# Will this change to a Trainium2 kernel pass its check?

The kernel runs 3 model parts in a row (pe, gru, lumina) on the 8 cores of one Trainium2 chip. It is written with Tile and Bass and kept as a source tree under src/, which a build step joins into one file. The check builds it, runs it in the instruction-level simulator with the race detector on, and compares the outputs with a reference. The source before the change passes.

## The change

~~~diff
--- a/src/common/banks.py
+++ b/src/common/banks.py
@@ -6,11 +6,10 @@
     ("pair", (4, 5), "start", "qkv", ("tile",)),
     ("v", (6,), "start", "qkv", ()),
     ("spare", (7,), "start", "qkv", ()),
-    ("max", (0, 1, 2), "att", "att", ()),
-    ("max_first", (1, 2, 3, 4), "att", "att", ("max",)),
-    ("score", (3, 4, 5), "att", "att", ("max_first",)),
+    ("max", (0, 2, 1, 3), "att", "att", ()),
+    ("score", (4, 5), "att", "att", ()),
     ("out", (6, 7), "att", "att", ()),
-    ("own", (1, 2), "att", "att", ("max", "max_first")),
+    ("own", (1, 2), "att", "att", ("max",)),
     ("mod", (0,), "att", "att", ("max",)),
     ("wo", (0, 1, 2, 3), "wo", "wo", ()),
     ("norm_b", (0, 1), "wo", "wo", ("wo",)),
--- a/src/common/softmax.py
+++ b/src/common/softmax.py
@@ -8,28 +8,22 @@
         if u >= len(self.banks):
             k.pe.after(*self.read[u - len(self.banks)])
         return u, self.banks[u % len(self.banks)]
-def max_unit(k, ring, q, keys, k0, n, out):
-    nc = k.nc
+def max_pair(k, ring, heads, out):
+    nc, n = k.nc, heads[0][1].shape[1]
     u, bank = ring.take(k)
-    ps = k.sb.bank(bank, -(-n // 512))
-    for at in range(0, n, 512):
-        m = min(512, n - at)
-        inst = nc.tensor.matmul(ps[:, at : at + m], lhsT=q, rhs=keys[:, k0 + at : k0 + at + m], start=True, stop=True)
+    for h, (q, keys) in enumerate(heads):
+        inst = nc.tensor.matmul(k.sb.bank(bank + h)[:, 0:n], lhsT=q, rhs=keys, start=True, stop=True)
     ring.written[u] = k.pe.mark(inst)
     k.dve.after(k.pe, ring.written[u])
-    ring.read[u] = (k.dve, k.dve.mark(nc.vector.reduce_max(out=out, in_=ps[:, 0:n], axis=AXIS.X)))
-def max_rows(k, m, mark, count, ring, q_row, copier):
+    scores = k.sb.bank(bank, 2).rearrange("p (h n) -> p h n", h=2)[:, :, 0:n]
+    ring.read[u] = (k.dve, k.dve.mark(nc.vector.reduce_max(out=out, in_=scores, axis=AXIS.X)))
+def max_rows(k, m, mark, ps, q_row, copier):
     nc = k.nc
-    u, bank = ring.take(k)
-    ps = k.sb.bank(bank)[64:65, 0 : count * P]
     k.pe.after(k.dve, mark)
-    for i in range(count):
+    for i in range(m.shape[1]):
         inst = nc.tensor.matmul(ps[:, i * P : (i + 1) * P], lhsT=m[:, i : i + 1], rhs=k.sb.k_minus[:, :], start=True, stop=True)
-    ring.written[u] = k.pe.mark(inst)
-    copier.after(k.pe, ring.written[u])
-    copy = nc.scalar.copy if copier is k.act else nc.vector.tensor_copy
-    ring.read[u] = (copier, copier.mark(copy(q_row, ps)))
-    return ring.read[u][1]
+    copier.after(k.pe, k.pe.mark(inst))
+    return copier.mark((nc.scalar.copy if copier is k.act else nc.vector.tensor_copy)(q_row, ps))
 def score_unit(k, ring, q, keys, n, scale, probs, probs_free):
     nc = k.nc
     u, bank = ring.take(k)
--- a/src/lumina/attention.py
+++ b/src/lumina/attention.py
@@ -15,8 +15,9 @@
         maxima[h] = k.dve.mark(nc.vector.reduce_max(out=sb.l_m2[:, 2 * h : 2 * h + 2], in_=ps.rearrange("p (t n) -> p t n", t=TILES), axis=AXIS.X))
     ring = softmax.Pass(BANKS_ROW)
     for h in range(HEADS):
-        copier = (k.act, k.act, k.dve)[h]
-        rows[h] = copier, softmax.max_rows(k, sb.l_m2[:, 2 * h : 2 * h + 2], maxima[h], TILES, ring, sb.l_qa[64:65, h], copier)
+        copier, (u, bank) = (k.act, k.act, k.dve)[h], ring.take(k)
+        row = sb.bank(bank)[64:65, 0 : TILES * P]
+        rows[h] = ring.read[u] = copier, softmax.max_rows(k, sb.l_m2[:, 2 * h : 2 * h + 2], maxima[h], row, sb.l_qa[64:65, h], copier)
     for h in range(HEADS):
         ps = sb.bank(BANKS_SCORE[h])
         k.pe.after(*rows[h])
--- a/src/pe/attention.py
+++ b/src/pe/attention.py
@@ -1,49 +1,52 @@
 from src.common import banks, softmax
 from src.common.names import AXIS, P
 from src.pe.config import CHUNKS, ORDER, SCALE, TILES
-PIECES = ((0, 512), (512, 768))
-BANKS_NARROW, BANKS_WIDE, BANKS_FIRST = banks.of("max")[:1], banks.of("max")[1:2], banks.of("max_first")[::2]
-BANKS_SCORE, BANKS_OUT, BANKS_EARLY = banks.of("score"), banks.of("out"), banks.of("tile")[:2]
+PIECES = ((0, 512), (512, 512), (1024, 256))
+BANKS_MAX, BANKS_SCORE, BANKS_OUT = banks.of("max")[:2], banks.of("score"), banks.of("out")
 JOBS = [(j, h) for j in range(len(CHUNKS)) for h in range(2)]
-WAIT, SPARE = 0, 15
-EARLY = 1
+SPARE = 24
 LATER = (1, 3)
+ROWS, ROW = (slice(0, 64), slice(64, 128)), (64, 0)
 class State:
     def __init__(self, k, p):
-        self.p = p
-        self.narrow, self.wide, self.wide_first = (softmax.Pass(slots) for slots in (BANKS_NARROW, BANKS_WIDE, BANKS_FIRST))
-        self.score_ring, self.early_ring = softmax.Pass(BANKS_SCORE), softmax.Pass(BANKS_EARLY)
+        self.p, self.ring, self.score_ring = p, softmax.Pass(BANKS_MAX), softmax.Pass(BANKS_SCORE)
         self.rows, self.scored, self.weighed, self.inverse, self.divided = {}, {}, {}, {}, {}
-        self.first, self.maxes, row = [], [], None
-        for i, job in enumerate(JOBS):
-            first, second, finish = max_units(k, self, job, i < EARLY)
-            self.first += first if i < EARLY else []
-            units = second if i < EARLY else [unit for pair in zip(first, second) for unit in pair]
-            at = 0 if i == 1 else 2
-            self.maxes += [*units[:at], *([row] if row else []), *units[at:]]
-            row = finish
-        self.maxes += [lambda: None, row]
+        self.first, self.maxes, self.combined, self.turned, rows = [], [], 0, 0, None
+        for j in range(len(CHUNKS)):
+            units, finish = max_units(k, self, j)
+            if j == 0:
+                self.first, self.maxes = units[::3], [*(unit for i, unit in enumerate(units) if i % 3), finish]
+            else:
+                self.maxes += [*units[:2], *([rows] if rows else []), *units[2:]]
+                rows = finish
+        self.maxes += [lambda: None, rows]
     def early(self, k, count):
         for _ in range(count):
             self.first.pop(0)()
-def max_units(k, s, job, early):
+def max_units(k, s, j):
     sb, nc = k.sb, k.nc
-    j, h = job
     _, _, t0, n, _, _ = CHUNKS[j]
     tiles = n // P
-    m, marks = sb.pe_m1[:, h, 0:tiles], []
+    m, marks = sb.pe_m1[:, :, 0:tiles], []
     def unit(t, i):
         k0, width = PIECES[i]
         if (t, i) == (0, 0):
             s.p.turns[ORDER.index(j), 0].hold(k.pe)
-        ring = ((s.early_ring if early else s.narrow), (s.wide if s.score_ring.count else s.wide_first))[i]
-        softmax.max_unit(k, ring, sb.pe_qa[:, h, t0 + t * P : t0 + (t + 1) * P], sb.pe_ka[:, h], k0, width, sb.pe_m2[:, h, t, i : i + 1])
-        if (t, i) == (tiles - 1, 1):
-            k.dve.after(*ring.read[ring.count - 1])
-            marks.append(k.dve.mark(nc.vector.reduce_max(out=m, in_=sb.pe_m2[:, h, 0:tiles], axis=AXIS.X)))
+            k.dve.after(k.dve, s.combined)
+        at = t0 + t * P
+        softmax.max_pair(k, s.ring, [(sb.pe_qa[ROWS[h], h, at : at + P], sb.pe_ka[ROWS[h], h, k0 : k0 + width]) for h in range(2)], sb.pe_m2[:, :, t, i])
+        if (t, i) == (tiles - 1, len(PIECES) - 1):
+            k.dve.after(*s.ring.read[s.ring.count - 1])
+            k.dve.after(k.pe, s.turned)
+            s.combined = k.dve.mark(nc.vector.reduce_max(out=m, in_=sb.pe_m2[:, :, 0:tiles], axis=AXIS.X))
+            marks.append(s.combined)
     def finish():
-        s.rows[job] = k.act, softmax.max_rows(k, m, marks[0], tiles, s.narrow, sb.pe_qa[64:65, h, t0 : t0 + n], k.act)
-    return [lambda t=t: unit(t, 0) for t in range(tiles)], [lambda t=t: unit(t, 1) for t in range(tiles)], finish
+        u, bank = s.ring.take(k)
+        for h, row in enumerate(ROW):
+            ps = sb.bank(bank + h)[row : row + 1, 0:n]
+            s.rows[j, h] = s.ring.read[u] = k.act, softmax.max_rows(k, m[:, h], marks[0], ps, sb.pe_qa[row : row + 1, h, t0 : t0 + n], k.act)
+        s.turned = k.pe.n
+    return [lambda t=t, i=i: unit(t, i) for t in range(tiles) for i in range(len(PIECES))], finish
 def units_of(job):
     tiles = 512 // CHUNKS[job[0]][3]
     return [(job, t, tiles) for t in range(0, TILES, tiles)]
@@ -89,22 +92,20 @@
     for which in range(2):
         p.turns[1, which].hold(k.pe)
     k.pe.after(k.pool, p.blank)
-    for pair in n.copied.values():
+    for pair in (*n.copied.values(), p.raw[1, 0], p.raw[2, 1]):
         k.pe.after(*pair)
     return State(k, p)
 def run(k, p, s, behind_projections, after_maxes):
     for n in (0, 2):
         p.turns[n, 1].hold(k.pe)
-    for n, which in ((1, 0), (2, 1)):
-        k.pe.after(*p.raw[n, which])
-    k.pe.after(*s.early_ring.read[s.early_ring.count - 1])
     maxes = s.maxes
     units = [unit for job in JOBS for unit in units_of(job)]
     later, last = {}, []
     for call in p.beside:
         maxes.pop(0)()
         call()
-    k.pe.after(*s.wide_first.read[s.wide_first.count - 1])
+    for turn in p.turns.values():
+        turn.hold(k.pe)
     beside = len(maxes)
     for i in range(len(units) + 2 + LATER[-1]):
         if i < len(units):
@@ -114,7 +115,7 @@
         if i == len(p.late):
             p.vectors()
             behind_projections()
-        while maxes and len(maxes) > beside - (i + 1 - WAIT) * beside / (len(units) - SPARE - WAIT):
+        while maxes and len(maxes) > beside - (i + 1) * beside / (len(units) - SPARE):
             maxes.pop(0)()
             if not maxes:
                 last = after_maxes()
--- a/src/pe/first.py
+++ b/src/pe/first.py
@@ -8,8 +8,8 @@
 BANKS_TILE = banks.of("tile")[:2], banks.of("tile")[2:3], banks.of("tile")[3:]
 def blank(k, i):
     sb, j, h = k.sb, i // 2 % 2, i % 2
-    cols = slice(640 * j, 640 * j + 640)
-    part, value = ((sb.pe_qa[64:128, h, cols], 0.0), (sb.pe_ka[64:128, h, cols], 1.0), (sb.pe_va[:, 5 * h : 5 * h + 5, 64:192], 1.0))[i // 4]
+    cols, rows = slice(640 * j, 640 * j + 640), attention.ROWS[1 - h]
+    part, value = ((sb.pe_qa[rows, h, cols], 0.0), (sb.pe_ka[rows, h, cols], 1.0), (sb.pe_va[:, 5 * h : 5 * h + 5, 64:192], 1.0))[i // 4]
     k.pool.after(k.pool, k.pool.n)
     return k.pool.chain(k.nc.gpsimd.memset(part, value))
 def gathered(table, cols):
@@ -139,7 +139,7 @@
     consts.load_minus(k, loads.minus)
     vectors.load_late(k, loads.late)
     p = f.p
-    part = project.product(k, p, 1, V, k.dve, 4)
+    part = [*project.product(k, p, 1, V, None, 4), *project.product(k, p, 2, Q, None, 4, project.BANKS_PRODUCT[V], lambda: p.raw[1, V])]
     part[0]()
     part[1]()
     f.summed(2, K, k.act)
@@ -147,10 +147,8 @@
     for i in (2, 3):
         s.early(k, 1)
         part[i]()
-    calls = lambda which, bank, free: project.product(k, p, 2, which, None, 4, bank, free)
-    part = calls(Q, project.BANKS_PRODUCT[V], lambda: p.raw[1, V])
     f.turn_values(0, 0, (k.act, f.tables[2]))
-    for i in range(2):
+    for i in (4, 5):
         s.early(k, 1)
         part[i]()
     f.turn_values(1, 256, (k.act, f.tables[2]))
@@ -164,9 +162,10 @@
         f.angled(2, Q)
         f.turn_values(2, 0, p.values[1])
         f.values(2, k.act)
-    part = (*part[2:], *calls(V, project.BANK_SPARE, lambda: p.values[1]))
-    p.beside = (part[0], lambda: [part[1](), part[2]()], part[3], part[4], part[5])
-    p.late = (lambda: None, last_values, lambda: None, queries)
+    part += project.product(k, p, 2, V, None, 4, project.BANK_SPARE, lambda: p.values[1])
+    none = lambda: None
+    p.beside = (*part[6:12], none, last_values, queries)
+    p.late = ()
     p.vectors = f.vectors
     return p, s
 
--- a/src/pe/layer.py
+++ b/src/pe/layer.py
@@ -37,9 +37,11 @@
         for key, out, in_ in down:
             k.stream.push(key, out, in_, marks)
     def after_maxes():
-        own.append(output.Own(k, loads.own, s.wide.read[s.wide.count - 1]))
+        free = s.ring.read[s.ring.count - 2], s.ring.read[s.ring.count - 1]
+        own.append(output.Own(k, loads.own, free))
         def column(j):
-            k.pe.after(*s.narrow.read[s.narrow.count - 1])
+            for pair in free:
+                k.pe.after(*pair)
             k.mod = mod.columns(k, k.silu, (j,))
         calls = [*(lambda j=j: column(j) for j in range(9)), lambda: own.append(mod.keep(k, k.mod))]
         for i, call in enumerate(own[0].calls()):
--- a/src/pe/output.py
+++ b/src/pe/output.py
@@ -7,22 +7,25 @@
     def __init__(self, k, batch, free):
         self.k = k
         batch.done(k.pe)
-        k.pe.after(*free)
+        for pair in free:
+            k.pe.after(*pair)
     def calls(self):
         return [lambda i=i: self.quarter(i) for i in range(4)]
     def quarter(self, i):
         k, nc, sb, half = self.k, self.k.nc, self.k.sb, i // 2
         ps = sb.bank_bf(BANKS_OWN[half])[:, 0 : 4 * OWN].rearrange("p (k t) -> p k t", k=4)
         for c in (2 * i, 2 * i + 1):
-            out = ps[:, c % 4, 0:P].rearrange("p (i b) -> p i b", i=8)
-            nc.tensor.transpose(out, sb.pe_xo[:, 0, c * P : (c + 1) * P], sb.k_ident.rearrange("p (b i) -> p i b", i=8))
+            nc.tensor.transpose(ps[:, c % 4, 0:P], sb.pe_xo[:, 0, c * P : (c + 1) * P], sb.k_ident[:, :])
             inst = nc.tensor.transpose(ps[:, c % 4, P:OWN], sb.pe_xo[:, 1, c * P : (c + 1) * P], sb.k_ident[:, 0:32])
         if i % 2:
             k.dve.after(k.pe, k.pe.mark(inst))
             k.dve.after(k.pool, k.cols)
             rows = slice(4 * half, 4 * half + 4)
-            bias = sb.v_bols[:, rows].unsqueeze(2).broadcast_to([P, 4, OWN])
-            self.mark = k.dve.mark(nc.vector.tensor_tensor(out=sb.pe_x2e[:, rows], in0=ps, in1=bias, op=ALU.add))
+            x, wide = sb.pe_x2e[:, rows], sb.v_bols[:, rows].unsqueeze(2)
+            by_block = x[:, :, A].rearrange("p k (i b) -> p k i b", b=16)
+            bias = wide.unsqueeze(3).broadcast_to([P, 4, 8, 16])
+            nc.vector.tensor_tensor(out=by_block, in0=ps[:, :, A].rearrange("p k (b i) -> p k i b", i=8), in1=bias, op=ALU.add)
+            self.mark = k.dve.mark(nc.vector.tensor_tensor(out=x[:, :, B], in0=ps[:, :, B], in1=wide.broadcast_to([P, 4, OWN - P]), op=ALU.add))
 def first_tokens(k, x_mark):
     nc, sb = k.nc, k.sb
     for j in range(2):
--- a/src/pe/plan.py
+++ b/src/pe/plan.py
@@ -33,7 +33,7 @@
     ("pe_angn2", A0 + 53248, (P, 2, 2, 32), BF, "start", "qkv"),
     ("pe_PT0", A0, (P, 10, 512), BF, "att", "att"),
     ("pe_PT1", A0 + 10240, (P, 10, 512), BF, "att", "att"),
-    ("pe_m2", A0 + 20480, (P, 2, 4, 2), F32, "att", "att"),
+    ("pe_m2", A0 + 20480, (P, 2, 4, 3), F32, "att", "att"),
     ("pe_m1", A0 + 20608, (P, 2, 4), BF, "att", "att"),
     ("pe_ln", A0 + 20672, (P, 512), F32, "att", "att"),
     ("pe_rl", A0 + 22720, (P, 512), F32, "att", "att"),
--- a/src/pe/project.py
+++ b/src/pe/project.py
@@ -71,7 +71,7 @@
     dst, before = (sb.pe_qa, sb.pe_ka)[which], s.turns.get((n - 1, which))
     if before:
         before.hold(k.pe)
-    outs = [(slice(64 * h, 64 * h + 64), dst[0:64, h, t0 : t0 + cols], line) for h in range(2)]
+    outs = [(slice(64 * h, 64 * h + 64), dst[64 * h : 64 * h + 64, h, t0 : t0 + cols], line) for h in range(2)]
     bank = BANKS_TURN[which] if bank is None else bank
     s.turns[n, which] = rope.add(k, s.read[n, which][1], bank, cols, sb.pe_t1[:, which, 0:cols], sb.pe_t2[:, which, 0:cols], outs)
 def turn_values(k, s, n, at, free):
~~~

## Review

This read asks how State and max_units in src/pe/attention.py order the maxima and the rows before the change.

~~~text
$ cat -n src/pe/attention.py | sed -n '1,80p'
1	from src.common import banks, softmax
2	from src.common.names import AXIS, P
3	from src.pe.config import CHUNKS, ORDER, SCALE, TILES
4	PIECES = ((0, 512), (512, 768))
5	BANKS_NARROW, BANKS_WIDE, BANKS_FIRST = banks.of("max")[:1], banks.of("max")[1:2], banks.of("max_first")[::2]
6	BANKS_SCORE, BANKS_OUT, BANKS_EARLY = banks.of("score"), banks.of("out"), banks.of("tile")[:2]
7	JOBS = [(j, h) for j in range(len(CHUNKS)) for h in range(2)]
8	WAIT, SPARE = 0, 15
9	EARLY = 1
10	LATER = (1, 3)
11	class State:
12	    def __init__(self, k, p):
13	        self.p = p
14	        self.narrow, self.wide, self.wide_first = (softmax.Pass(slots) for slots in (BANKS_NARROW, BANKS_WIDE, BANKS_FIRST))
15	        self.score_ring, self.early_ring = softmax.Pass(BANKS_SCORE), softmax.Pass(BANKS_EARLY)
16	        self.rows, self.scored, self.weighed, self.inverse, self.divided = {}, {}, {}, {}, {}
17	        self.first, self.maxes, row = [], [], None
18	        for i, job in enumerate(JOBS):
19	            first, second, finish = max_units(k, self, job, i < EARLY)
20	            self.first += first if i < EARLY else []
21	            units = second if i < EARLY else [unit for pair in zip(first, second) for unit in pair]
22	            at = 0 if i == 1 else 2
23	            self.maxes += [*units[:at], *([row] if row else []), *units[at:]]
24	            row = finish
25	        self.maxes += [lambda: None, row]
26	    def early(self, k, count):
27	        for _ in range(count):
28	            self.first.pop(0)()
29	def max_units(k, s, job, early):
30	    sb, nc = k.sb, k.nc
31	    j, h = job
32	    _, _, t0, n, _, _ = CHUNKS[j]
33	    tiles = n // P
34	    m, marks = sb.pe_m1[:, h, 0:tiles], []
35	    def unit(t, i):
36	        k0, width = PIECES[i]
37	        if (t, i) == (0, 0):
38	            s.p.turns[ORDER.index(j), 0].hold(k.pe)
39	        ring = ((s.early_ring if early else s.narrow), (s.wide if s.score_ring.count else s.wide_first))[i]
40	        softmax.max_unit(k, ring, sb.pe_qa[:, h, t0 + t * P : t0 + (t + 1) * P], sb.pe_ka[:, h], k0, width, sb.pe_m2[:, h, t, i : i + 1])
41	        if (t, i) == (tiles - 1, 1):
42	            k.dve.after(*ring.read[ring.count - 1])
43	            marks.append(k.dve.mark(nc.vector.reduce_max(out=m, in_=sb.pe_m2[:, h, 0:tiles], axis=AXIS.X)))
44	    def finish():
45	        s.rows[job] = k.act, softmax.max_rows(k, m, marks[0], tiles, s.narrow, sb.pe_qa[64:65, h, t0 : t0 + n], k.act)
46	    return [lambda t=t: unit(t, 0) for t in range(tiles)], [lambda t=t: unit(t, 1) for t in range(tiles)], finish
47	def units_of(job):
48	    tiles = 512 // CHUNKS[job[0]][3]
49	    return [(job, t, tiles) for t in range(0, TILES, tiles)]
50	def score(k, s, job, t, tiles):
51	    sb, (j, h) = k.sb, job
52	    _, _, t0, n, _, _ = CHUNKS[j]
53	    probs = (sb.pe_PT0, sb.pe_PT1)[h]
54	    if t == 0:
55	        k.pe.after(*s.rows[job])
56	    free = (k.pe, s.weighed.get((j - 1, h, t + tiles - 1)))
57	    keys = [sb.pe_ka[:, h, u * P : (u + 1) * P] for u in range(t, t + tiles)]
58	    s.scored[job, t] = softmax.score_unit(k, s.score_ring, sb.pe_qa[:, h, t0 : t0 + n], keys, n, SCALE, probs[:, t : t + tiles, 0:n], free)
59	def value(k, s, job, t, tiles):
60	    sb, (j, h) = k.sb, job
61	    n = CHUNKS[j][3]
62	    probs = (sb.pe_PT0, sb.pe_PT1)[h]
63	    if t == 0:
64	        k.pe.after(k.dve, s.divided.get((j - 1, h)))
65	    for u in range(t, t + tiles):
66	        s.weighed[j, h, u] = softmax.value_unit(k, sb.bank(BANKS_OUT[h])[:, 0:n], sb.pe_va[:, u, h * P : h * P + P], probs[:, u, 0:n], s.scored[job, t], u == 0, u == TILES - 1)
67	def invert(k, s, job):
68	    sb, (j, h) = k.sb, job
69	    n = CHUNKS[j][3]
70	    mine, sums = softmax.halves(h == 1)
71	    k.act.after(k.pe, s.weighed[j, h, TILES - 1])
72	    k.act.after(k.dve, s.divided.get((j - 1, h)))
73	    k.act.chain(softmax.log(k, sb.pe_ln[mine, 0:n], sb.bank(BANKS_OUT[h])[sums, 0:n]))
74	    s.inverse[job] = k.act.mark(softmax.inverse(k, sb.pe_rl[mine, 0:n], sb.pe_ln[mine, 0:n]))
75	def divide(k, s, job):
76	    sb, (j, h) = k.sb, job
77	    _, _, _, n, each, own = CHUNKS[j]
78	    mine = softmax.halves(h == 1)[0]
79	    src = sb.bank(BANKS_OUT[h])[mine, 0:n].rearrange("p (c w) -> p c w", w=each)
80	    rec = sb.pe_rl[mine, 0:n].rearrange("p (c w) -> p c w", w=each)
~~~

The same file continues past line 80. This read asks which waits begin and run hold on the tensor engine, and in what order maxima, scores and weighted sums are issued.

~~~text
$ cat -n src/pe/attention.py | sed -n '81,132p'
81	    k.dve.after(k.act, s.inverse[job])
82	    s.divided[job] = k.dve.mark(k.nc.vector.tensor_mul(sb.pe_mix[mine, :, own : own + each], src, rec))
83	    if h == 1:
84	        k.pool.after(k.dve, s.divided[job])
85	        k.x.scatter(f"mix{j}", sb.pe_mixall[:, :, own : own + each], sb.pe_mix[:, :, own : own + each])
86	        if j < 2:
87	            k.x.arrived(k.pool, f"mix{j}")
88	def begin(k, p, n):
89	    for which in range(2):
90	        p.turns[1, which].hold(k.pe)
91	    k.pe.after(k.pool, p.blank)
92	    for pair in n.copied.values():
93	        k.pe.after(*pair)
94	    return State(k, p)
95	def run(k, p, s, behind_projections, after_maxes):
96	    for n in (0, 2):
97	        p.turns[n, 1].hold(k.pe)
98	    for n, which in ((1, 0), (2, 1)):
99	        k.pe.after(*p.raw[n, which])
100	    k.pe.after(*s.early_ring.read[s.early_ring.count - 1])
101	    maxes = s.maxes
102	    units = [unit for job in JOBS for unit in units_of(job)]
103	    later, last = {}, []
104	    for call in p.beside:
105	        maxes.pop(0)()
106	        call()
107	    k.pe.after(*s.wide_first.read[s.wide_first.count - 1])
108	    beside = len(maxes)
109	    for i in range(len(units) + 2 + LATER[-1]):
110	        if i < len(units):
111	            score(k, s, *units[i])
112	        if i < len(p.late):
113	            p.late[i]()
114	        if i == len(p.late):
115	            p.vectors()
116	            behind_projections()
117	        while maxes and len(maxes) > beside - (i + 1 - WAIT) * beside / (len(units) - SPARE - WAIT):
118	            maxes.pop(0)()
119	            if not maxes:
120	                last = after_maxes()
121	        if last:
122	            last.pop(0)()
123	        if 2 <= i < len(units) + 2:
124	            job, t, tiles = units[i - 2]
125	            k.pe.after(*p.values[(1, 1, 1, 1, 2, 2, 2, 2, 0, 0)[t]])
126	            value(k, s, job, t, tiles)
127	            if t + tiles == TILES:
128	                later[i + LATER[0]] = lambda job=job: invert(k, s, job)
129	                later[i + LATER[1]] = lambda job=job: divide(k, s, job)
130	        if i in later:
131	            later[i]()
132	    return s
~~~

src/pe/attention.py lines 88 to 131 showed that the old run waits for the early ring, for p.raw and for the keys' turns 0 and 2 before the maxima. This read asks what softmax.Pass, score_unit and value_unit wait for and record per bank.

~~~text
$ cat -n src/common/softmax.py | sed -n '1,52p'
1	from src.common.names import ACT, AXIS, P
2	class Pass:
3	    def __init__(self, banks):
4	        self.banks, self.count, self.written, self.read = banks, 0, {}, {}
5	    def take(self, k):
6	        u = self.count
7	        self.count += 1
8	        if u >= len(self.banks):
9	            k.pe.after(*self.read[u - len(self.banks)])
10	        return u, self.banks[u % len(self.banks)]
11	def max_unit(k, ring, q, keys, k0, n, out):
12	    nc = k.nc
13	    u, bank = ring.take(k)
14	    ps = k.sb.bank(bank, -(-n // 512))
15	    for at in range(0, n, 512):
16	        m = min(512, n - at)
17	        inst = nc.tensor.matmul(ps[:, at : at + m], lhsT=q, rhs=keys[:, k0 + at : k0 + at + m], start=True, stop=True)
18	    ring.written[u] = k.pe.mark(inst)
19	    k.dve.after(k.pe, ring.written[u])
20	    ring.read[u] = (k.dve, k.dve.mark(nc.vector.reduce_max(out=out, in_=ps[:, 0:n], axis=AXIS.X)))
21	def max_rows(k, m, mark, count, ring, q_row, copier):
22	    nc = k.nc
23	    u, bank = ring.take(k)
24	    ps = k.sb.bank(bank)[64:65, 0 : count * P]
25	    k.pe.after(k.dve, mark)
26	    for i in range(count):
27	        inst = nc.tensor.matmul(ps[:, i * P : (i + 1) * P], lhsT=m[:, i : i + 1], rhs=k.sb.k_minus[:, :], start=True, stop=True)
28	    ring.written[u] = k.pe.mark(inst)
29	    copier.after(k.pe, ring.written[u])
30	    copy = nc.scalar.copy if copier is k.act else nc.vector.tensor_copy
31	    ring.read[u] = (copier, copier.mark(copy(q_row, ps)))
32	    return ring.read[u][1]
33	def score_unit(k, ring, q, keys, n, scale, probs, probs_free):
34	    nc = k.nc
35	    u, bank = ring.take(k)
36	    ps = k.sb.bank(bank)[:, 0 : len(keys) * n].rearrange("p (t n) -> p t n", n=n)
37	    for t, tile in enumerate(keys):
38	        inst = nc.tensor.matmul(ps[:, t], lhsT=tile, rhs=q, start=True, stop=True)
39	    ring.written[u] = k.pe.mark(inst)
40	    k.act.after(k.pe, ring.written[u])
41	    k.act.after(*probs_free)
42	    ring.read[u] = (k.act, k.act.mark(nc.scalar.activation(out=probs, in_=ps, func=ACT.Exp, scale=scale)))
43	    return ring.read[u][1]
44	def value_unit(k, out, values, probs, probs_mark, first, last):
45	    k.pe.after(k.act, probs_mark)
46	    return k.pe.mark(k.nc.tensor.matmul(out, lhsT=values, rhs=probs, start=first, stop=last))
47	def halves(odd):
48	    return (slice(64, 128), slice(0, 64)) if odd else (slice(0, 64), slice(64, 128))
49	def log(k, out, sums):
50	    return k.nc.scalar.activation(out=out, in_=sums, func=ACT.Ln)
51	def inverse(k, out, logs):
52	    return k.nc.scalar.activation(out=out, in_=logs, func=ACT.Exp, scale=-1.0)
~~~

src/pe/attention.py lines 5 and 6 took its banks from src/common/banks.py by name. This read asks how the names max, score, tile, pair and spare map to banks and how the overlap tuple is checked.

~~~text
$ cat -n src/common/banks.py | sed -n '1,67p'
1	from src.common.stages import STAGES
2	ROWS = (
3	    ("tile", (0, 1, 4, 5), "start", "qkv", ()),
4	    ("q", (2,), "start", "qkv", ()),
5	    ("k", (3,), "start", "qkv", ()),
6	    ("pair", (4, 5), "start", "qkv", ("tile",)),
7	    ("v", (6,), "start", "qkv", ()),
8	    ("spare", (7,), "start", "qkv", ()),
9	    ("max", (0, 1, 2), "att", "att", ()),
10	    ("max_first", (1, 2, 3, 4), "att", "att", ("max",)),
11	    ("score", (3, 4, 5), "att", "att", ("max_first",)),
12	    ("out", (6, 7), "att", "att", ()),
13	    ("own", (1, 2), "att", "att", ("max", "max_first")),
14	    ("mod", (0,), "att", "att", ("max",)),
15	    ("wo", (0, 1, 2, 3), "wo", "wo", ()),
16	    ("norm_b", (0, 1), "wo", "wo", ("wo",)),
17	    ("wo_b", (6,), "wo", "wo", ()),
18	    ("norm", (4, 5), "wo", "wo", ()),
19	    ("warm_wo", (3,), "wo", "wo", ("wo",)),
20	    ("up", (0, 1, 2, 3, 6, 7, 4, 5), "up", "up", ()),
21	    ("down", (0, 1, 2, 3), "down", "down", ()),
22	    ("rows0", (4, 7), "gru_out", "gru_out", ()),
23	    ("gate_rx", (0, 1), "gru", "gru", ()),
24	    ("gate_z", (2, 3), "gru", "gru", ()),
25	    ("gate_h", (4,), "gru", "gru", ()),
26	    ("state", (5, 6), "down", "gru", ()),
27	    ("warm_gru", (7,), "gru", "gru", ()),
28	    ("shift", (7, 3), "gru", "gru", ("gate_z", "warm_gru")),
29	    ("angles", (1,), "gru", "gru", ("gate_rx",)),
30	    ("late", (1, 3), "gru", "gru_out", ("gate_rx", "gate_z", "shift", "angles")),
31	    ("norm_x", (0, 2), "gru_out", "l_in", ()),
32	    ("rows1_late", (5,), "gru_out", "l_in", ()),
33	    ("down_last", (5,), "l_in", "l_in", ("rows1_late",)),
34	    ("warm_in", (3,), "l_in", "l_in", ()),
35	    ("pack", (0, 1, 2), "l_qkv", "l_qkv", ()),
36	    ("mean", (3, 4), "l_qkv", "l_qkv", ()),
37	    ("rows0_last", (5,), "l_qkv", "l_qkv", ()),
38	    ("l_v", (6, 7), "l_qkv", "l_qkv", ()),
39	    ("l_score", (0, 1, 2), "l_att", "l_att", ()),
40	    ("l_max", (3, 4, 5), "l_att", "l_att", ()),
41	    ("l_out", (3, 4, 5), "l_att", "l_att", ("l_max",)),
42	    ("l_row", (6, 7), "l_att", "l_att", ()),
43	    ("warm_att", (7,), "l_att", "l_att", ("l_row",)),
44	    ("early", (7,), "l_att", "l_att", ("l_row", "warm_att")),
45	    ("part", (0, 1, 2, 6), "l_wo", "l_wo", ()),
46	    ("sum", (7, 0), "l_wo", "l_wo", ("part",)),
47	    ("rows1_early", (2,), "l_wo", "l_wo", ("part",)),
48	    ("l_norm", (3, 4), "l_wo", "l_wo", ()),
49	    ("warm_wo2", (5,), "l_wo", "l_wo", ()),
50	    ("gate", (0, 2), "l_ff", "l_ff", ()),
51	    ("gated", (1, 6), "l_ff", "l_ff", ()),
52	    ("part2", (3, 4, 5, 7), "l_down", "l_down", ()),
53	    ("sum2", (0, 6), "l_down", "l_down", ()),
54	    ("rows2", (1, 2), "l_down", "l_down", ()),
55	)
56	def checked(rows):
57	    stage, table = STAGES.index, {}
58	    for i, (name, banks, first, last, _) in enumerate(rows):
59	        for other, others, a, b, _ in rows[:i]:
60	            meet = stage(first) <= stage(b) and stage(a) <= stage(last) and set(banks) & set(others)
61	            assert not meet or other in rows[i][4], (other, name)
62	        table[name] = banks
63	    return table
64	TABLE = checked(ROWS)
65	def of(name):
66	    banks = TABLE[name]
67	    return banks[0] if len(banks) == 1 else banks
~~~

src/pe/attention.py used p.turns, p.raw, p.beside and p.late; the change to src/pe/first.py redefines the last two. This read asks how the first phase writes the tables, the blank rows and the projections.

~~~text
$ cat -n src/pe/first.py | sed -n '1,80p'
1	from src.common import banks, consts, rope, tables, vectors
2	from src.common.warm import warm
3	from src.lumina import mod
4	from src.pe import attention, norm, project
5	from src.pe.config import CHUNKS, GATHERED, LOCAL, ORDER, by_block
6	from src.pe.project import K, Q, V
7	IDLE = (4, 2, 1)
8	BANKS_TILE = banks.of("tile")[:2], banks.of("tile")[2:3], banks.of("tile")[3:]
9	def blank(k, i):
10	    sb, j, h = k.sb, i // 2 % 2, i % 2
11	    cols = slice(640 * j, 640 * j + 640)
12	    part, value = ((sb.pe_qa[64:128, h, cols], 0.0), (sb.pe_ka[64:128, h, cols], 1.0), (sb.pe_va[:, 5 * h : 5 * h + 5, 64:192], 1.0))[i // 4]
13	    k.pool.after(k.pool, k.pool.n)
14	    return k.pool.chain(k.nc.gpsimd.memset(part, value))
15	def gathered(table, cols):
16	    src, out = cols.rearrange("p (t i c h) -> p i c h t", t=8, i=8, c=8), []
17	    for i in GATHERED:
18	        first, blocks, at, n, _, _ = CHUNKS[i]
19	        dst = table[:, at : at + n].rearrange("p (c i h t) -> p i c h t", c=8, i=blocks, t=8)
20	        out.append((dst, src[:, first : first + blocks]))
21	    return out
22	class First:
23	    def __init__(self, k, loads):
24	        self.k, self.loads, self.n, self.p = k, loads, norm.Norm(), project.Chunks()
25	        self.angles, self.fold, self.make, self.tables = rope.Tables(k.sb.pe_angx, project.BANK_SPARE), project.Fold(), {}, {}
26	    def sums(self, t, *halves):
27	        norm.sums(self.k, self.n, t, self.loads.x[t], halves)
28	    def root(self, t):
29	        norm.root(self.k, self.n, t)
30	    def blank(self, *parts):
31	        for i in parts:
32	            self.p.blank = blank(self.k, i)
33	    def scale(self, t):
34	        norm.scale(self.k, self.n, t)
35	    def turn(self, t):
36	        norm.turn(self.k, self.n, t, BANKS_TILE[t], project.BANK_SPARE, IDLE[t])
37	    def send(self):
38	        norm.send(self.k, self.n, BANKS_TILE[norm.OWN])
39	    def keep(self, t):
40	        norm.keep(self.k, self.n, t, BANKS_TILE[t])
41	    def early(self):
42	        self.vector = vectors.turn_early(self.k, self.loads.early, project.BANKS_PRODUCT[V])
43	    def bias(self):
44	        project.fold_bias(self.k, self.fold, self.loads.qkv, self.vector)
45	    def gain(self):
46	        project.fold_gain(self.k, self.fold, self.vector)
47	    def ready(self, n):
48	        for pair in self.fold.scaled:
49	            self.k.pe.after(*pair)
50	        norm.ready(self.k, self.n, self.k.pe, ORDER[n])
51	    def product(self, n, which, line=None):
52	        for part in project.product(self.k, self.p, n, which, line):
53	            part()
54	    def turn_values(self, n, at, free):
55	        project.turn_values(self.k, self.p, n, at, free)
56	    def values(self, n, line):
57	        project.values(self.k, self.p, n, line)
58	    def spread(self, *which):
59	        sb, c = self.k.sb, CHUNKS[LOCAL]
60	        tables = (sb.pe_cosT, sb.pe_sinT)
61	        self.loads.angles.done(self.k.pool)
62	        if which:
63	            jobs = [(sb.pe_angn[:, a], lambda cols, a=a: gathered(tables[a], cols)) for a in which]
64	        else:
65	            jobs = [(sb.pe_angn2[:, a], lambda cols, a=a: [(by_block(tables[a], c), cols.rearrange("p (i c b) -> p i c b", c=8, b=16))]) for a in range(2)]
66	        self.make[which] = self.angles.spread(self.k, jobs)
67	    def table(self, *which):
68	        mark = self.make[which]()
69	        for n in (1, 2) if which else (0,):
70	            self.tables[n] = mark
71	    def angled(self, n, which):
72	        project.angled(self.k, self.p, n, self.tables[n], which)
73	    def summed(self, n, which, line, bank=None):
74	        project.summed(self.k, self.p, n, which, line, bank)
75	    def vectors(self):
76	        k = self.k
77	        self.p.turns[2, Q].hold(k.pe)
78	        k.cols = vectors.turn(k, self.loads.late, project.BANK_SPARE)
79	    def condition(self):
80	        k = self.k
~~~

The same file runs to line 171, and its changed hunks start at lines 8, 139, 147 and 164. This read asks in what order early maxima, projections, turns and value copies are issued there.

~~~text
$ cat -n src/pe/first.py | sed -n '81,160p'
81	        k.pe.after(k.dve, self.vector)
82	        k.silu = mod.condition(k, self.loads.cond, project.BANKS_PRODUCT[V])
83	        tables.use(k, tables.ATTENTION)
84	def run(k, loads):
85	    f = First(k, loads)
86	    loads.consts.done(k.pe)
87	    for rows in (slice(32, 64), slice(64, 128)):
88	        k.pool.chain(k.nc.gpsimd.memset(k.sb.pe_xo[rows, 1], 0.0))
89	    f.sums(0, 0, 1)
90	    f.root(0)
91	    f.sums(1, 0)
92	    f.scale(0)
93	    warm(k, project.BANK_SPARE, 3)
94	    f.early()
95	    f.turn(0)
96	    f.sums(1, 1)
97	    f.root(1)
98	    f.send()
99	    f.sums(2, 0, 1)
100	    f.root(2)
101	    f.condition()
102	    f.scale(1)
103	    f.turn(1)
104	    f.keep(1)
105	    f.scale(2)
106	    f.turn(2)
107	    f.keep(2)
108	    f.bias()
109	    f.gain()
110	    f.blank(0, 1)
111	    f.spread()
112	    warm(k, project.BANK_SPARE, 3)
113	    f.table()
114	    f.spread(0)
115	    f.ready(0)
116	    f.product(0, K)
117	    f.product(0, Q)
118	    f.angled(0, K)
119	    f.table(0)
120	    f.product(0, V, k.dve)
121	    f.angled(0, Q)
122	    f.spread(1)
123	    f.blank(2, 3, 4, 5, 6, 7)
124	    f.summed(0, K, k.act)
125	    f.summed(0, Q, k.dve)
126	    f.table(1)
127	    warm(k, BANKS_TILE[norm.OWN][0], 8)
128	    f.ready(1)
129	    f.product(1, K)
130	    f.product(1, Q)
131	    f.angled(1, K)
132	    f.summed(1, K, k.act)
133	    f.ready(2)
134	    f.product(2, K)
135	    f.angled(1, Q)
136	    f.summed(1, Q, k.act)
137	    f.angled(2, K)
138	    f.blank(8, 9)
139	    consts.load_minus(k, loads.minus)
140	    vectors.load_late(k, loads.late)
141	    p = f.p
142	    part = project.product(k, p, 1, V, k.dve, 4)
143	    part[0]()
144	    part[1]()
145	    f.summed(2, K, k.act)
146	    s = attention.begin(k, p, f.n)
147	    for i in (2, 3):
148	        s.early(k, 1)
149	        part[i]()
150	    calls = lambda which, bank, free: project.product(k, p, 2, which, None, 4, bank, free)
151	    part = calls(Q, project.BANKS_PRODUCT[V], lambda: p.raw[1, V])
152	    f.turn_values(0, 0, (k.act, f.tables[2]))
153	    for i in range(2):
154	        s.early(k, 1)
155	        part[i]()
156	    f.turn_values(1, 256, (k.act, f.tables[2]))
157	    f.values(0, k.act)
158	    f.values(1, k.act)
159	    loads.minus.done(k.pe)
160	    def queries():
~~~

The change moves the key and query rows of head 1 to partitions 64 to 127 in src/pe/project.py line 74. This read asks how product, summed and turn_values name their banks, readers and waits.

~~~text
$ cat -n src/pe/project.py | sed -n '1,80p'
1	from src.common import banks, rope
2	from src.common.names import ACT, P
3	from src.pe import norm
4	from src.pe.config import CHUNKS, KC, ORDER
5	Q, K, V = range(3)
6	BANKS_PRODUCT, BANKS_TURN, BANK_SPARE = [banks.of(n) for n in ("q", "k", "v")], banks.of("pair"), banks.of("spare")
7	BY_ACT = (0, 1)
8	class Fold:
9	    scaled, columns = (), 0
10	def fold_bias(k, f, weights, early):
11	    nc, sb = k.nc, k.sb
12	    weights.done(k.pe)
13	    k.pe.after(k.dve, early)
14	    ps = sb.bank(BANKS_PRODUCT[Q])
15	    for i in range(3):
16	        for c in range(KC):
17	            nc.tensor.matmul(ps[:, i : i + 1], lhsT=sb.w_qkv[:, i, c], rhs=sb.v_ba[:, c : c + 1], start=(c == 0), stop=False)
18	        inst = nc.tensor.matmul(ps[:, i : i + 1], lhsT=sb.v_bqkv[:, i], rhs=sb.k_ones[0:1, 0:1], start=False, stop=True)
19	    f.columns = k.pe.mark(inst)
20	def fold_gain(k, f, early):
21	    nc, sb = k.nc, k.sb
22	    for line in (k.act, k.dve):
23	        line.after(k.pe, f.columns)
24	        line.after(k.dve, early)
25	    nc.vector.tensor_copy(sb.v_cqk[:, :], sb.bank(BANKS_PRODUCT[Q])[:, 0:3])
26	    for c in range(KC):
27	        w, gain = sb.w_qkv[:, :, c], sb.v_gaf[:, c : c + 1]
28	        if c in BY_ACT:
29	            by_act = nc.scalar.activation(out=w, in_=w, func=ACT.Copy, scale=gain)
30	        else:
31	            by_dve = nc.vector.tensor_scalar_mul(w, w, gain)
32	    f.scaled = (k.act, k.act.mark(by_act)), (k.dve, k.dve.mark(by_dve))
33	class Chunks:
34	    def __init__(self):
35	        self.raw, self.read, self.turns, self.turned, self.values = {}, {}, {}, {}, {}
36	def raw(k, n, which):
37	    cols = CHUNKS[ORDER[n]][3]
38	    return (k.sb.pe_vb[:, n % 2] if which == V else k.sb.pe_qb[:, n % 2, which])[:, 0:cols]
39	def product(k, s, n, which, line=None, parts=1, bank=None, free=None):
40	    nc, sb, i, each = k.nc, k.sb, ORDER[n], KC // parts
41	    ps = sb.bank(BANKS_PRODUCT[which] if bank is None else bank)[:, 0 : CHUNKS[i][3]]
42	    def part(first):
43	        if n and not first:
44	            k.pe.after(*(free() if free else s.raw[n - 1, which]))
45	        for c in range(first, first + each):
46	            inst = nc.tensor.matmul(ps, lhsT=sb.w_qkv[:, which, c], rhs=norm.columns(k, i, c), start=(c == 0), stop=(c == KC - 1))
47	        if first + each == KC:
48	            out(inst)
49	    def out(inst):
50	        copier, dst, bias = line or k.act, raw(k, n, which), sb.v_cqk[:, which : which + 1]
51	        copier.after(k.pe, k.pe.mark(inst))
52	        copier.after(*s.read.get((n - 2, which), (k.act, 0)))
53	        if copier is k.act:
54	            inst = nc.scalar.activation(out=dst, in_=ps, func=ACT.Identity, bias=bias, scale=1.0)
55	        else:
56	            inst = nc.vector.tensor_scalar_add(dst, ps, bias)
57	        s.raw[n, which] = copier, copier.mark(inst)
58	    return [lambda at=at: part(at) for at in range(0, KC, each)]
59	def angled(k, s, n, tables, which):
60	    sb = k.sb
61	    _, _, t0, cols, _, _ = CHUNKS[ORDER[n]]
62	    before = s.turns.get((n - 1, which))
63	    k.dve.after(k.act, tables)
64	    s.read[n, which] = k.dve, rope.products(
65	        k, raw(k, n, which), s.raw[n, which], sb.pe_cosT[:, t0 : t0 + cols], sb.pe_sinT[:, t0 : t0 + cols],
66	        sb.pe_t1[:, which, 0:cols], sb.pe_t2[:, which, 0:cols], before.turned if before else None,
67	    )
68	def summed(k, s, n, which, line, bank=None):
69	    sb = k.sb
70	    _, _, t0, cols, _, _ = CHUNKS[ORDER[n]]
71	    dst, before = (sb.pe_qa, sb.pe_ka)[which], s.turns.get((n - 1, which))
72	    if before:
73	        before.hold(k.pe)
74	    outs = [(slice(64 * h, 64 * h + 64), dst[0:64, h, t0 : t0 + cols], line) for h in range(2)]
75	    bank = BANKS_TURN[which] if bank is None else bank
76	    s.turns[n, which] = rope.add(k, s.read[n, which][1], bank, cols, sb.pe_t1[:, which, 0:cols], sb.pe_t2[:, which, 0:cols], outs)
77	def turn_values(k, s, n, at, free):
78	    cols = CHUNKS[ORDER[n]][3]
79	    ps = k.sb.bank_bf(BANK_SPARE)[:, at : at + cols]
80	    k.pe.after(*free)
~~~

src/pe/project.py lines 39 to 58 showed that product waits through free or the previous raw, and lines 77 to 80 start turn_values in the spare bank. src/pe/first.py lines 142 to 158 showed early maxima beside the projections of V at n = 1 and Q at n = 2, where n is a place in ORDER. This read asks what queries and last_values do in the rest of the file.

~~~text
$ cat -n src/pe/first.py | sed -n '158,171p'
158	    f.values(1, k.act)
159	    loads.minus.done(k.pe)
160	    def queries():
161	        k.pe.after(*p.values[2])
162	        f.summed(2, Q, k.act, project.BANK_SPARE)
163	    def last_values():
164	        f.angled(2, Q)
165	        f.turn_values(2, 0, p.values[1])
166	        f.values(2, k.act)
167	    part = (*part[2:], *calls(V, project.BANK_SPARE, lambda: p.values[1]))
168	    p.beside = (part[0], lambda: [part[1](), part[2]()], part[3], part[4], part[5])
169	    p.late = (lambda: None, last_values, lambda: None, queries)
170	    p.vectors = f.vectors
171	    return p, s
~~~

src/pe/project.py line 76 hands outs with source rows and destination rows to rope.add. This read asks which engine writes the sums, what hold waits for, and which marks the object keeps.

~~~text
$ cat -n src/common/rope.py | sed -n '1,53p'
1	from src.common.names import P
2	class Tables:
3	    def __init__(self, wide, bank):
4	        self.wide, self.bank, self.turned, self.copied = wide, bank, 0, 0
5	    def spread(self, k, jobs):
6	        nc, at = k.nc, 0
7	        k.pool.after(k.pe, self.turned)
8	        for angles, _ in jobs:
9	            n = angles.shape[1]
10	            src = angles.unsqueeze(3).broadcast_to([P, n, 32, 2])
11	            for half in range(2):
12	                spread = k.pool.mark(nc.gpsimd.tensor_copy(self.wide[:, at : at + n, half], src))
13	            at += n
14	        return lambda: self.turn(k, jobs, spread)
15	    def turn(self, k, jobs, spread):
16	        nc, sb, at = k.nc, k.sb, 0
17	        k.pe.after(k.pool, spread)
18	        k.pe.after(k.act, self.copied)
19	        ps, todo = sb.bank_bf(self.bank), []
20	        for angles, copies in jobs:
21	            n = angles.shape[1]
22	            for t in range(at, at + n):
23	                src = self.wide[:, t].rearrange("p h i two -> p (h i two)")
24	                inst = nc.tensor.transpose(ps[:, t * P : (t + 1) * P], src, sb.k_ident[:, :])
25	            todo += copies(ps[:, at * P : (at + n) * P])
26	            at += n
27	        self.turned = k.pe.mark(inst)
28	        k.act.after(k.pe, self.turned)
29	        for dst, src in todo:
30	            self.copied = k.act.mark(nc.scalar.copy(dst, src))
31	        return self.copied
32	class Turn:
33	    def __init__(self, raw, turned, read):
34	        self.raw, self.turned, self.read = raw, turned, read
35	    def hold(self, line):
36	        for pair in self.read:
37	            line.after(*pair)
38	def products(k, raw, raw_mark, cos, sin, t1, t2, free):
39	    k.dve.after(*raw_mark)
40	    k.dve.after(k.pe, free)
41	    k.nc.vector.tensor_mul(t1, raw, cos)
42	    return k.dve.mark(k.nc.vector.tensor_mul(t2, raw, sin))
43	def add(k, mark, bank, n, t1, t2, outs):
44	    nc, sb = k.nc, k.sb
45	    ps = sb.bank(bank)[:, 0:n]
46	    k.pe.after(k.dve, mark)
47	    nc.tensor.matmul(ps, lhsT=sb.k_ident[:, :], rhs=t1, start=True, stop=False)
48	    turned = k.pe.mark(nc.tensor.matmul(ps, lhsT=sb.k_turn[:, :], rhs=t2, start=False, stop=True))
49	    read = []
50	    for rows, dst, line in outs:
51	        line.after(k.pe, turned)
52	        read.append((line, line.mark((nc.scalar.copy if line is k.act else nc.vector.tensor_copy)(dst, ps[rows]))))
53	    return Turn(mark, turned, read)
~~~

The chunk table gives offsets and sizes for the maxima loops. This read asks what CHUNKS, ORDER, TILES, OWN and by_block are, to compute the tiles per chunk and the number of units.

~~~text
$ cat -n src/pe/config.py | sed -n '1,13p'
1	from src.common.names import CORES, P
2	TOKENS, WIDTH, HIDDEN = 1280, 1024, 4096
3	KC = WIDTH // P
4	TILES = TOKENS // P
5	OWN = TOKENS // CORES
6	EPS = 1e-5
7	SCALE = 0.125
8	CHUNKS = ((0, 4, 0, 512, 64, 0), (4, 4, 512, 512, 64, 64), (8, 2, 1024, 256, 32, 128))
9	GATHERED, LOCAL = (0, 1), 2
10	ORDER = (LOCAL, *GATHERED)
11	def by_block(ap, chunk):
12	    _, blocks, at, n, _, _ = chunk
13	    return ap[:, at : at + n].rearrange("p (c i b) -> p i c b", c=CORES, i=blocks)
~~~

Hazards to settle: banks 0 to 3 under paired maxima, bank 7 before vectors, pe_m2 growing, stale m1 or m2, and lost waits on p.raw. src/pe/first.py line 78 starts vectors.turn in the spare bank 7, and p.vectors would now run at step 0 of run. This read asks which engine reads bank 7 there.

~~~text
$ cat -n src/common/vectors.py | sed -n '1,66p'
1	from src.common.names import BF, F32, P
2	LIST = (
3	    ("pe_b_o", 8), ("pe_ls_a", 8), ("pe_g_m", 8), ("pe_b_m", 8), ("pe_b_down", 8), ("pe_ls_m", 8), ("pe_b_up", 32),
4	    ("lumina_b_mod", 9),
5	)
6	HEADS = (("lumina_gq", "lumina_g_qn", "lumina_g_qn"), ("lumina_gk", "lumina_g_kn", "lumina_g_kn"), ("lumina_gqk", "lumina_g_qn", "lumina_g_kn"))
7	COL, _n = {}, 0
8	for _name, _rows in LIST:
9	    COL[_name] = (_n, _rows)
10	    _n += _rows
11	for _name, _a, _b in HEADS:
12	    COL[_name] = (_n, 1)
13	    _n += 1
14	N_ALL = _n
15	ROWS = (
16	    ("v_rows", 1792, (P, P), BF, "start", "att"),
17	    ("v_cols", 2048, (P, P), F32, "start", "end"),
18	    ("v_bols", 2560, (P, 8), F32, "start", "end"),
19	    ("v_bdls", 2592, (P, 8), F32, "start", "end"),
20	    ("v_ba", 2624, (P, 8), BF, "start", "end"),
21	    ("v_gaf", 1568, (P, 8), F32, "start", "end"),
22	    ("v_cqk", 2656, (P, 3), F32, "start", "end"),
23	    ("v_st", 1600, (P, 3, 2, 6), F32, "start", "end"),
24	    ("v_mv", 1760, (P, 3, 2), F32, "start", "end"),
25	    ("v_rs", 3840, (P, 3), F32, "start", "end"),
26	)
27	def col(k, name, i=0, count=1):
28	    at, rows = COL[name]
29	    assert i + count <= rows
30	    return k.sb.v_cols[:, at + i : at + i + count]
31	def rows_of(ap):
32	    flat = ap[:, :].flatten() if len(ap.shape) == 2 else ap[:]
33	    return flat.rearrange("(r p) -> r p", p=P)
34	def load_early(k, batch):
35	    sb, ins, engine = k.sb, k.ins, k.nc.scalar
36	    row = lambda name: ins[name][:].rearrange("(r p) -> r p", r=1)
37	    for i, name in enumerate(("pe_g_a", "pe_b_a")):
38	        batch.load(engine, sb.v_gb[:, i], row(name))
39	    for i, name in enumerate(("pe_b_q", "pe_b_k", "pe_b_v")):
40	        batch.load(engine, sb.v_bqkv[:, i], row(name))
41	def turn_early(k, batch, bank):
42	    nc, sb, ps = k.nc, k.sb, k.sb.bank(bank)[:, 0:16]
43	    batch.done(k.pe)
44	    for i in range(2):
45	        for c in range(8):
46	            inst = nc.tensor.matmul(ps[:, 8 * i + c : 8 * i + c + 1], lhsT=sb.v_gb[:, i, c:1024:8], rhs=sb.k_ones[0:1, 0:1], start=True, stop=True)
47	    k.dve.after(k.pe, k.pe.mark(inst))
48	    nc.vector.tensor_copy(sb.v_gaf[:, :], ps[:, 0:8])
49	    return k.dve.mark(nc.vector.tensor_copy(sb.v_ba[:, :], ps[:, 8:16]))
50	def load_late(k, batch):
51	    ins, engine = k.ins, k.nc.gpsimd
52	    for name, n in LIST:
53	        batch.load(engine, k.sb.v_rows[COL[name][0] : COL[name][0] + n, :], rows_of(ins[name]))
54	    for name, a, b in HEADS:
55	        at = COL[name][0]
56	        for i, src in enumerate((a, b)):
57	            batch.load(engine, k.sb.v_rows[at : at + 1, 64 * i : 64 * i + 64], ins[src][:].rearrange("(r p) -> r p", r=1))
58	def turn(k, batch, bank):
59	    nc, sb = k.nc, k.sb
60	    n = N_ALL
61	    ps = sb.bank_bf(bank)[:, 0:n]
62	    batch.done(k.pe)
63	    k.act.after(k.pe, k.pe.mark(nc.tensor.transpose(ps, sb.v_rows[0:n, :], sb.k_ident[0:n, 0:n])))
64	    k.pool.after(k.act, k.act.mark(nc.scalar.copy(sb.v_cols[:, 0:n], ps)))
65	    nc.gpsimd.tensor_mul(sb.v_bols[:, :], col(k, "pe_b_o", 0, 8), col(k, "pe_ls_a", 0, 8))
66	    return k.pool.chain(nc.gpsimd.tensor_mul(sb.v_bdls[:, :], col(k, "pe_b_down", 0, 8), col(k, "pe_ls_m", 0, 8)))
~~~

src/pe/attention.py lines 92 and 93 wait on n.copied before the early maxima. This read asks which bank readers n.copied holds, so that banks 0, 1, 4 and 5 of the tile row are free.

~~~text
$ cat -n src/pe/norm.py | sed -n '1,60p'
1	from src.common import consts
2	from src.common.names import ALU, CORES, P
3	from src.common.warm import warm
4	from src.pe.config import CHUNKS, EPS, GATHERED, KC, LOCAL
5	OWN, LAST = 0, (1, 2)
6	class Norm:
7	    def __init__(self):
8	        self.sums, self.stats, self.roots, self.rows, self.turned, self.copied = {}, {}, {}, {}, {}, {}
9	def rows_of(k, t):
10	    return k.sb.pe_x[:, t - 1] if t else k.sb.pe_xo[:, 0]
11	def sums(k, s, t, x_batch, halves):
12	    x_batch.done(k.dve)
13	    for half in halves:
14	        s.sums[t] = k.dve.mark(k.nc.vector.bn_stats(k.sb.v_st[:, t, half], rows_of(k, t)[:, 512 * half : 512 * half + 512]))
15	def root(k, s, t):
16	    nc, sb, rs = k.nc, k.sb, k.sb.v_rs[:, t : t + 1]
17	    k.dve.after(k.dve, s.sums[t])
18	    s.stats[t] = k.dve.mark(nc.vector.bn_aggr(sb.v_mv[:, t], sb.v_st[:, t].rearrange("p a b -> p (a b)")))
19	    k.pool.after(k.dve, s.stats[t])
20	    k.pool.chain(nc.gpsimd.tensor_scalar_add(rs, sb.v_mv[:, t, 1:2], EPS))
21	    s.roots[t] = k.pool.mark(consts.inverse_root(k, rs, 1))
22	def scale(k, s, t):
23	    nc, sb = k.nc, k.sb
24	    k.dve.after(k.pool, s.roots[t])
25	    k.dve.after(k.dve, s.stats[t])
26	    s.rows[t] = k.dve.mark(
27	        nc.vector.tensor_scalar(out=sb.pe_hn[:, t], in0=rows_of(k, t), scalar1=sb.v_mv[:, t, 0:1], scalar2=sb.v_rs[:, t : t + 1], op0=ALU.subtract, op1=ALU.mult)
28	    )
29	def turn(k, s, t, banks, spare, idle):
30	    warm(k, spare, idle)
31	    k.pe.after(k.dve, s.rows[t])
32	    for i, ps in enumerate(turned(k, banks)):
33	        for c in range(ps.shape[1]):
34	            chunk = i * ps.shape[1] + c
35	            inst = k.nc.tensor.transpose(ps[:, c], k.sb.pe_hn[:, t, chunk:1024:KC], k.sb.k_ident[:, :])
36	        s.turned[t, i] = k.pe.mark(inst)
37	def turned(k, banks):
38	    each = KC // len(banks)
39	    return [k.sb.bank_bf(bank)[:, 0 : each * P].rearrange("p (k t) -> p k t", k=each) for bank in banks]
40	def send(k, s, banks):
41	    nc, hs, half = k.nc, k.sb.pe_hs, KC // 2
42	    for i, (line, copy, ps) in enumerate(zip((k.act, k.dve), (nc.scalar.copy, nc.vector.tensor_copy), turned(k, banks))):
43	        line.after(k.pe, s.turned[OWN, i])
44	        dst = hs[:, half * i : half * i + half].rearrange("p k (i b) -> p k i b", b=16)
45	        s.copied[OWN, i] = line, line.mark(copy(dst, ps.rearrange("p k (b i) -> p k i b", i=8)))
46	        k.pool.after(*s.copied[OWN, i])
47	    k.x.gather("h", k.sb.pe_hT[:, :, :, :].rearrange("p r k t -> p r (k t)"), hs[:, :, :].rearrange("p k t -> p (k t)"))
48	def keep(k, s, t, banks):
49	    _, blocks, _, _, _, _ = CHUNKS[LOCAL]
50	    dst = k.sb.pe_hT2[:, :, :].rearrange("p k (c i b) -> p k i c b", c=CORES, i=blocks)[:, :, t - LAST[0]]
51	    k.act.after(k.pe, s.turned[t, 0])
52	    s.copied[t] = k.act, k.act.mark(k.nc.scalar.copy(dst, turned(k, banks)[0].rearrange("p k (c b) -> p k c b", b=16)))
53	def columns(k, i, c):
54	    own, n = CHUNKS[i][5], CHUNKS[i][4]
55	    return k.sb.pe_hT[:, :, c, own : own + n] if i in GATHERED else k.sb.pe_hT2[:, c]
56	def ready(k, s, line, i):
57	    if i in GATHERED:
58	        k.x.arrived(line, "h")
59	    for t in () if i in GATHERED else LAST:
60	        line.after(*s.copied[t])
~~~

vectors.turn and norm.py lines 45 and 52 gave bank readers. The grown pe_m2 ends at 20480 + 2*4*3*4 = 20576, below pe_m1 at 20608. Does the changed kernel pass the check?

## Verdict

1. The change pairs both heads' maxima in banks (0,1) and (2,3), moves head 1 to partitions 64 to 127, and starts vectors at step 0.
2. Banks: begin waits for n.copied (norm.py 45, 52), p.raw[1,0] and p.raw[2,1] before banks 0 to 3 are written; Pass.take guards reuse, and finish keeps the later act mark. Score banks 4 and 5 follow the hold on every turn. Own and mod wait for the last two ring readers.
3. pe_m2 and pe_m1: unit (0,0) waits for s.combined before overwriting pe_m2; the combine waits for s.turned before overwriting pe_m1.
4. Order: nine pops beside projections run eight units and finish 0. Of 21 left, the 15th, finish 1, falls at step 17, before step 20; finish 2 at step 24, before step 40. Waits name increments already issued.
5. Bank 7: vectors.turn is read by act (vectors.py 64); the value at step 12 waits for a later act mark.
6. Values: blank rows and copied rows stay complementary; maximum rows 64 and 0 meet keys of 1.0; the Own permutation gives the same i*16+b from b*8+i.
7. Open: whether three free dimensions fit tensor_tensor is not proved. The kernel likely passes.

Forecast: passes.

## The check

~~~text
tile_stack_pe_gru_lumina.py: 48 modules, 2315 lines
Relative error of output 0 in the simulator: 2.944e-03
Relative error of output 1 in the simulator: 4.073e-03
Relative error of output 2 in the simulator: 4.555e-03
1 passed
~~~

## What the pass rests on

The check answered that the changed kernel passes, as forecast, with relative errors of at most 4.555e-03. The remaining question is what the check reports when after_maxes in src/pe/layer.py no longer makes the tensor engine wait for the last ring reader before Own reuses bank 1.

The last entry of s.ring is the later of the two act copies that finish makes for chunk 2, one out of each bank of a pair. With 12 + 12 + 6 units and 3 finishes the last take is number 32, which is even, so its pair is banks 0 and 1. At step 24 quarter 0 of Own transposes into bank 1 directly afterwards. The wait for this last reader is what holds those transposes back. Without it the act copy of row 0 for head 1 and the transposes meet in bank 1 with nothing ordering them, likely a reported data race.

~~~diff
--- a/src/pe/layer.py
+++ b/src/pe/layer.py
@@ -37,7 +37,7 @@
         for key, out, in_ in down:
             k.stream.push(key, out, in_, marks)
     def after_maxes():
-        free = s.ring.read[s.ring.count - 2], s.ring.read[s.ring.count - 1]
+        free = (s.ring.read[s.ring.count - 2],)
         own.append(output.Own(k, loads.own, free))
         def column(j):
             for pair in free:
~~~

Data race: the race detector should stop the run with a RaceCondition on psum_banks, between the tensor engine's transpose into bank 1 and the act copy that reads row 0 of bank 1.

~~~text
tile_stack_pe_gru_lumina.py: 48 modules, 2315 lines
E   concourse.bass_interp.WorkerRaceCondition: Worker process crashed during simulation: 1 (exit code 1), 2 (exit code 1), 3 (exit code 1), 4 (exit code 1), 5 (exit code 1), 6 (exit code 1), 7 (exit code 1), 8 (exit code 1)
E   Worker 1 raised bass_rust.PsumBankConflict: PSUM bank conflict (core 0): Activation READ(psum_banks) and the earlier PE WRITE(psum_banks) both use PSUM bank 0, partitions 64-95, and nothing orders them: the earlier instruction is PE instruction #349 and engine Activation is only synchronized with PE instructions through #329. Two engines may not access one 2048-byte PSUM bank within the same 32-partition quadrant at the same time, reads included and whether or not their bytes overlap (here partitions 0-127 on PE and 64-64 on Activation): the bank is one single-ported RAM per partition and the hardware does not arbitrate. On trn2 the NEFF runs to completion and NRT reports TRAINIUM_NC_ERROR_TYPE_PSUM_COLLISION (NRT_EXEC_COMPLETED_WITH_ERR, code 1004), a colliding read can return corrupted data and a colliding Activation or DVE write is mostly dropped; measured for every pairing of a PE write, an Activation read or write and a DVE read or write in one block, clean across quadrants and across banks. Order the two with a semaphore wait, or put them on different banks. (neuron-cc's sc
E   Prior Instruction I-1490 :  PE Matmult out=[dt.float32@psum_banks_set:[[4096, 128], [1, 1]]] in=[dt.bfloat16@timed_kernel/l_silu_182_set+11:[[12, 128], [1, 1]], dt.bfloat16@timed_kernel/l_w_mod_178_set+12672:[[13824, 128], [1, 128]]] start_tensor_calc=False stop_tensor_calc=True tile_size=(128, 128) tile_position=(0, 0)  update:S[line_pe]++1 layer=timed_kernel
E   Current Instruction I-1456 : ACT TensorCopy wait:S[line_pe]>=111 out=[dt.bfloat16@timed_kernel/pe_qa_128_set+164864:[[2560, 1], [1, 256]]] in=[dt.float32@psum_banks_set+262144:[[4096, 1], [1, 256]]]  update:S[line_act]++1 layer=timed_kernel
E   Prior WRITE AP: PhysicalAccessPattern(ap=[[4096, 128], [1, 1]], offset=0, dtype=dt.float32, dynamic_ap_info=None, memref='psum_banks', memsetref='psum_banks_set', shape_register=None, bass_ap=None)
E   Current READ AP: PhysicalAccessPattern(ap=[[4096, 1], [1, 256]], offset=262144, dtype=dt.float32, dynamic_ap_info=None, memref='psum_banks', memsetref='psum_banks_set', shape_register=None, bass_ap=None)
E   Prior Instruction Traceback:
E     File "test_sim_stack_pe_gru_lumina.py", line 1161, in test_tile_stack_pe_gru_lumina
E       _rtest()
E     File "test_sim_stack_pe_gru_lumina.py", line 867, in test_tile_stack_pe_gru_lumina
E       _ret = tile_stack_pe_gru_lumina_kernel(tc, ins, outs)
E     File "src/main.py:35, in tile_stack_pe_gru_lumina_kernel
E       schedule__run(k)
E     File "src/schedule.py:15, in schedule__run
E       schedule__stages(k)
E     File "src/schedule.py:21, in schedule__stages
E       y, last_product, entry, angles = pe_layer__run(k)
E     File "src/pe/layer.py:50, in pe_layer__run
E       pe_attention__run(k, projected, s, behind_projections, after_maxes)
E     File "src/pe/attention.py:123, in pe_attention__run
E       last.pop(0)()
E     File "src/pe/layer.py:46, in <lambda>
E       calls = [*(lambda j=j: column(j) for j in range(9)), lambda: own.append(lumina_mod__keep(k, k.mod))]
E     File "src/pe/layer.py:45, in column
E       k.mod = lumina_mod__columns(k, k.silu, (j,))
E     File "src/lumina/mod.py:28, in lumina_mod__columns
E       inst = lumina_mod__chunk(k, j, silu)
E     File "src/lumina/mod.py:24, in lumina_mod__chunk
E       inst = nc.tensor.matmul(sb.bank(lumina_mod__BANK)[:, j : j + 1], lhsT=sb.l_w_mod[:, c, j * common_names__P : (j + 1) * common_names__P], rhs=sb.l_silu[:, c : c + 1], start=(c == 0), stop=(c == lumina_config__KC - 1))
E   Current Instruction Traceback:
E     File "test_sim_stack_pe_gru_lumina.py", line 1161, in test_tile_stack_pe_gru_lumina
E       _rtest()
E     File "test_sim_stack_pe_gru_lumina.py", line 867, in test_tile_stack_pe_gru_lumina
E       _ret = tile_stack_pe_gru_lumina_kernel(tc, ins, outs)
E     File "src/main.py:35, in tile_stack_pe_gru_lumina_kernel
E       schedule__run(k)
E     File "src/schedule.py:15, in schedule__run
E       schedule__stages(k)
E     File "src/schedule.py:21, in schedule__stages
E       y, last_product, entry, angles = pe_layer__run(k)
...
E       s.rows[j, h] = s.ring.read[u] = k.act, common_softmax__max_rows(k, m[:, h], marks[0], ps, sb.pe_qa[row : row + 1, h, t0 : t0 + n], k.act)
E     File "src/common/softmax.py:26, in common_softmax__max_rows
E       return copier.mark((nc.scalar.copy if copier is k.act else nc.vector.tensor_copy)(q_row, ps))
E   (The other workers' errors are in this exception's `raised`, and on stderr.)
1 failed
~~~

## Why

In the passing version, after_maxes in src/pe/layer.py puts the last two readers of s.ring into free, and the tensor engine waits for both before Own's transposes and the mod columns. With the last one, head 1's act copy in finish, left out, the run failed with PsumBankConflict: nothing ordered a mod column matmul in bank 0 and head 0's act copy of row 64. That bears out the wait for the mod columns; bank 1 and the other waits are not isolated.

The verdict held, but the probe's forecast looked at Own and bank 1 alone: column waits through the same free, and the reported conflict lies in bank 0.

Before and after the change, Own and mod waited for the last recorded reader of the ring whose banks they took; the changed kernel failed without it.

Read before the verdict: src/pe/attention.py:1-80, src/pe/attention.py:81-132, src/common/softmax.py:1-52, src/common/banks.py:1-67, src/pe/first.py:1-80, src/pe/first.py:81-160, src/pe/project.py:1-80, src/pe/first.py:158-171, src/common/rope.py:1-53, src/pe/config.py:1-13, src/common/vectors.py:1-66, src/pe/norm.py:1-60.
